# Will this change to a Trainium2 kernel pass its check?

The kernel runs 3 model parts in a row (starcoder3, gmlpb, pe) on the 8 cores of one Trainium2 chip. It is written with Tile and Bass and kept as a source tree under src/, which a build step joins into one file. The check builds it, runs it in the instruction-level simulator with the race detector on, and compares the outputs with a reference. The source before the change passes.

## The change

~~~diff
--- a/src/common/weave.py
+++ b/src/common/weave.py
@@ -23,8 +23,10 @@
                 mixed[u] = att.out_credit[before.bank] = k.ACT.mark(k.act.copy(out, psum))
         yield i
     return mixed
-def run(k, name, att, banks, iterations, it, mix):
+def run(k, name, att, banks, iterations, it, mix, before=None):
     with section(k, name):
+        if before:
+            before()
         for _ in range(iterations):
             next(it)
         att.over()
--- a/src/pe/layer.py
+++ b/src/pe/layer.py
@@ -47,8 +47,7 @@
         send_parts(k, meet, [(t, j) for t in range(TILES) for j in range(COLS)])
         high[0].write()
         owned.base(k, 0, lambda cols: m["gm_y"][0:48, :])
-        k.rest.sums(1)
-        warm(k, 4, "pe_parts")
+        warm(k, 6, "pe_parts")
         with section(k, "pe_mid"):
             sums, turns, spare = Ring([0, 1]), Ring([2, 3]), Ring([4])
             ready = owned.collect_attention(k, sums)
@@ -59,8 +58,8 @@
             spare.over(k)
         table(k, ACT.Gelu_apprx_tanh)
         meet.gather_turned(m["pe_h2"][:], m["pe_h2_own"])
+        k.rest.sums(5)
         owned.base(k, 1, lambda cols: m["pe_x4"][:, cols])
-        k.rest.sums(4)
     outs = recv + [one.all[:] for one in high[1:]] + [half[:] for half in halves]
     with meeting(k, outs, refills=False) as meet:
         for one in high[1:]:
--- a/src/starcoder3/attend.py
+++ b/src/starcoder3/attend.py
@@ -45,12 +45,14 @@
         if t == 1:
             which = (range(3), range(3, 6), ())[late % HEADS]
         work = [lambda mixed, j=j: project(self.k, self.parts, t, j, mixed[t]) for j in which]
+        if late % HEADS == 0:
+            work = [lambda mixed: None] * len(work) + work
         return queries + work + [self.extra.pop(0) for _ in range(min(2, len(self.extra)))]
     def mixed_out(self, t):
         psum = self.k.bank(OUT)[:, 0 : P * HEADS].rearrange("q (h t) -> q h t", h=HEADS)
         return self.k.mem["sc_mix"][:, :, P * t : P * t + P], psum
-    def run(self, name, iterations):
-        run_woven(self.k, name, self.att, self.banks, iterations, self.it, "sc_mix")
+    def run(self, name, iterations, before=None):
+        run_woven(self.k, name, self.att, self.banks, iterations, self.it, "sc_mix", before)
 def send(k, meet, tiles):
     for t in tiles:
         meet.scatter_rows(k.mem[f"sc_recv{t}"][:], k.mem[f"sc_part{t}"][:])
--- a/src/starcoder3/layer.py
+++ b/src/starcoder3/layer.py
@@ -16,7 +16,7 @@
 def first_loads(k):
     k.stream.send(loads.rows(k))
     k.side_stream.send([loads.affine(k)])
-    k.stream.send([load for g in range(4) for load in loads.w_kv(k, g)])
+    k.stream.send([load for g in range(4) for load in loads.w_kv(k, g)], max_dma_last_dim=1536)
     k.stream.send([loads.w_q(k, g) for g in range(4)], max_dma_last_dim=2304)
 def other_vectors(k):
     name, dmas = k.vec.loads(1, gm_loads.vectors(k) + pe_loads.vectors(k))
@@ -40,16 +40,15 @@
         ln1.tables(k)
     k.stream.hold(["sc_h1B1"])
     k.stream.send(loads.residual(k))
-    k.stream.send([loads.w_o(k, h) for h in range(3)] + [loads.w_up(k, g) for g in range(2)])
+    k.stream.send([loads.w_o(k, h) for h in range(3)] + [loads.w_up(k, g) for g in range(3)])
     other_vectors(k)
     for c in (A, B):
         residual.add_bias(k, c, "b_o")
-    k.queries = q.Queries(k)
-    k.queries.run()
 def attention(k):
-    m, woven = k.mem, attend.Woven(k, k.queries)
+    queries = q.Queries(k)
+    m, woven = k.mem, attend.Woven(k, queries)
     outs = [m[f"sc_recv{t}"][:] for t in range(TILES)] + [m[f"sc_h2{c.name}{half}"][:] for c in (A, B) for half in range(2)]
-    woven.run("sc_att0", 5)
+    woven.run("sc_att0", 5, queries.run)
     with meeting(k, outs) as meet:
         woven.run("sc_att0b", 3)
         attend.send(k, meet, [0])
@@ -59,7 +58,7 @@
         def sum_piece(mixed, j):
             residual.collect_piece(k, A, j, woven.banks)
         k.stream.hold(["sc_recv1"])
-        k.stream.send([loads.w_up(k, g) for g in range(2, 4)] + [loads.w_down(k, b) for b in range(3)])
+        k.stream.send([loads.w_up(k, 3)] + [loads.w_down(k, b) for b in range(3)])
         woven.run("sc_att1", 1)
         woven.extra = [lambda mixed, j=j: sum_piece(mixed, j) for j in range(COLS)]
         woven.parts.evacuate_by(("act",))
@@ -70,11 +69,12 @@
         woven.run("sc_att4", 1)
         parts = Parts(k, Ring(BANKS["rest"]), ("act",))
         def last_pieces(half):
-            attend.project(k, parts, TILES - 1, half)
+            for j in (range(2), range(2, 3))[half]:
+                attend.project(k, parts, TILES - 1, j)
             parts.banks.over(k)
         residual.turn_and_send(k, A, meet, BANKS["turn_a"], last_pieces)
         with section(k, "sc_att5"):
-            for j in range(2, COLS):
+            for j in range(3, COLS):
                 attend.project(k, parts, TILES - 1, j)
             parts.banks.over(k)
         attend.send(k, meet, range(3, TILES))
--- a/src/starcoder3/q.py
+++ b/src/starcoder3/q.py
@@ -1,5 +1,5 @@
 from src.common.arena import BANKS
-from src.common.order import Ring, section
+from src.common.order import Ring
 from src.common.rope import Rotation
 from src.common.rows import by_tile, natural
 from src.starcoder3.config import A, B, CHUNKS, HALF, HEADS, KT, P, PIECE, SCALE
@@ -33,16 +33,14 @@
         self.ready["k", c] = self.rotation.finish(out[:, c.cols], raw, None, cos[:, c.cols], sin[:, c.cols], by_tile)
     def run(self):
         k = self.k
-        with section(k, "sc_q"):
-            for head in range(HEADS):
-                products(k, head, A, range(HALF))
-            for head in range(HEADS):
-                k.over(self.start(head, A, products(k, head, A, range(HALF, KT))), bank_of(head, A))
-                if head:
-                    self.finish()
-            self.keys(A)
-            self.finish()
-            self.rotation.banks.over(k)
+        for head in range(HEADS):
+            products(k, head, A, range(HALF))
+        for head in range(HEADS):
+            k.over(self.start(head, A, products(k, head, A, range(HALF, KT))), bank_of(head, A))
+            if head:
+                self.finish()
+            else:
+                self.keys(A)
     def jobs(self, banks):
         def some(head, n):
             point = products(self.k, head, B, range(PIECE * n, PIECE * (n + 1)))
@@ -50,8 +48,8 @@
                 banks.free(self.start(head, B, point), at=head)
         order = [(0, 0), (0, 1), (1, 0)], [(1, 1), (2, 0), (2, 1)], [(0, 2), (0, 3)], [(1, 2), (1, 3)], [(2, 2), (2, 3)]
         jobs = [[lambda mixed, one=one: some(*one) for one in ones] for ones in order] + [[]]
-        for i in (3, 4, 5):
-            jobs[i].append(lambda mixed: self.finish())
-        jobs[4].append(lambda mixed: self.keys(B))
+        for i in (0, 3, 4, 5):
+            jobs[i].insert(0, lambda mixed: self.finish())
+        jobs[1].append(lambda mixed: self.keys(B))
         return jobs
 
~~~

## Review

The change moves the starcoder3 query pass into the section sc_att0, reorders its rotation finishes and keys, shifts weight loads and pe sums, and splits projections. This look opens the unchanged q.py: in what order do products, start, finish and keys run on the engines, and which banks do they use?

~~~text
$ cat -n src/starcoder3/q.py | sed -n '1,56p'
1	from src.common.arena import BANKS
2	from src.common.order import Ring, section
3	from src.common.rope import Rotation
4	from src.common.rows import by_tile, natural
5	from src.starcoder3.config import A, B, CHUNKS, HALF, HEADS, KT, P, PIECE, SCALE
6	def bank_of(head, chunk):
7	    return BANKS["queries"][head + HEADS * CHUNKS.index(chunk)]
8	def products(k, head, c, tiles):
9	    m, out = k.mem, by_tile(k.bank(bank_of(head, c))[:, 0 : c.size])
10	    for kt in tiles:
11	        w = m[f"sc_wq{kt // PIECE}"][:, kt % PIECE, P * head : P * head + P]
12	        moving = natural(m[f"sc_h1{c.name}{kt // HALF}"][:, :, kt % HALF, :], 0, c.n)
13	        product = k.pe.matmul(out, w, moving, start=kt == 0, stop=kt == KT - 1)
14	    return k.PE.mark(product)
15	class Queries:
16	    def __init__(self, k):
17	        self.k, self.raws, self.begun = k, Ring([f"sc_raw{i}" for i in range(3)]), []
18	        self.rotation = Rotation(k, "half_turn", self.raws, [f"sc_turn{i}" for i in range(4)], Ring(BANKS["rotation"]))
19	        self.ready = {}
20	    def start(self, head, c, product):
21	        k, psum = self.k, self.k.bank(bank_of(head, c))[:, 0 : c.size]
22	        _, point = self.rotation.start(psum, product, k.vec("sc_b_q", head), SCALE)
23	        self.begun.append((head, c, self.raws.at, point))
24	        return point
25	    def finish(self):
26	        m, (head, c, at, point) = self.k.mem, self.begun.pop(0)
27	        out, cos, sin = m["sc_q"][:, head, c.cols], m["sc_cos"][:, c.cols], m["sc_sin"][:, c.cols]
28	        raw = m[self.raws.buffers[at]][:, 0 : c.size]
29	        self.ready[head, c] = self.rotation.finish(out, raw, point, cos, sin, at=at)
30	    def keys(self, c):
31	        m = self.k.mem
32	        raw, out, cos, sin = natural(m["sc_k_raw"][:], c.first, c.n), m["sc_kT"], m["sc_cos"], m["sc_sin"]
33	        self.ready["k", c] = self.rotation.finish(out[:, c.cols], raw, None, cos[:, c.cols], sin[:, c.cols], by_tile)
34	    def run(self):
35	        k = self.k
36	        with section(k, "sc_q"):
37	            for head in range(HEADS):
38	                products(k, head, A, range(HALF))
39	            for head in range(HEADS):
40	                k.over(self.start(head, A, products(k, head, A, range(HALF, KT))), bank_of(head, A))
41	                if head:
42	                    self.finish()
43	            self.keys(A)
44	            self.finish()
45	            self.rotation.banks.over(k)
46	    def jobs(self, banks):
47	        def some(head, n):
48	            point = products(self.k, head, B, range(PIECE * n, PIECE * (n + 1)))
49	            if n == 3:
50	                banks.free(self.start(head, B, point), at=head)
51	        order = [(0, 0), (0, 1), (1, 0)], [(1, 1), (2, 0), (2, 1)], [(0, 2), (0, 3)], [(1, 2), (1, 3)], [(2, 2), (2, 3)]
52	        jobs = [[lambda mixed, one=one: some(*one) for one in ones] for ones in order] + [[]]
53	        for i in (3, 4, 5):
54	            jobs[i].append(lambda mixed: self.finish())
55	        jobs[4].append(lambda mixed: self.keys(B))
56	        return jobs
~~~

q.py line 3 imports src/common/rope.py, which likely holds the rotation that q.py uses. This look opens it: which tiles and rings does a rotation take at its start, and does finish release them in a fixed order?

~~~text
$ cat -n src/common/rope.py | sed -n '1,26p'
1	from src.common.kern import ACT, OP
2	class Rotation:
3	    def __init__(self, k, turn, raws, temps, banks):
4	        self.k, self.turn, self.raws, self.temps, self.banks = k, turn, raws, temps, banks
5	    def start(self, psum, ready, bias, scale):
6	        k = self.k
7	        raw = k.mem[self.raws.take(k.ACT)][:, 0 : psum.shape[-1]]
8	        k.ACT.wait(ready)
9	        return raw, k.ACT.mark(k.act.activation(raw, psum, ACT.Identity, bias=bias, scale=scale))
10	    def finish(self, out, raw, ready, cos, sin, view=lambda ap: ap, at=None):
11	        k, n = self.k, cos.shape[-1]
12	        bank = k.bank(self.banks.take(k.PE))[:, 0:n]
13	        k.PE.wait(ready)
14	        turned = k.PE.mark(k.pe.matmul(view(bank), k.mem[self.turn][:], raw, start=True, stop=True))
15	        self.temps = self.temps[2:] + self.temps[:2]
16	        t1, t2 = (k.mem[self.temps[i]][:, 0:n] for i in range(2))
17	        k.DVE.wait(ready)
18	        k.DVE.mark(k.dve.tensor_tensor(view(t1), raw, view(cos), OP.mult))
19	        k.DVE.wait(turned)
20	        free = k.DVE.mark(k.dve.tensor_tensor(t2, bank, sin, OP.mult))
21	        k.DVE.wait_own()
22	        self.banks.free(free)
23	        done = k.DVE.mark(k.dve.tensor_tensor(out, t1, t2, OP.add))
24	        if at is not None:
25	            self.raws.free([turned, free], at)
26	        return done
~~~

q.py line 2 imports Ring and section from src/common/order.py. This look opens it: how do Ring, its free and over calls, and section order the instructions, and what does each refuse?

~~~text
$ cat -n src/common/order.py | sed -n '1,49p'
1	from contextlib import contextmanager
2	class Line:
3	    def __init__(self, k, engine, name):
4	        self.k, self.engine, self.count = k, engine, 0
5	        self.sem = k.tc.alloc_semaphore(name)
6	    def mark(self, instruction):
7	        instruction.then_inc(self.sem, 1)
8	        self.count += 1
9	        return self, self.count, self.k.section_id
10	    def wait(self, *points):
11	        for point in points:
12	            if isinstance(point, list):
13	                self.wait(*point)
14	            elif point and point[2] == self.k.section_id:
15	                self.engine.wait_ge(point[0].sem, point[1])
16	    def wait_own(self):
17	        self.engine.wait_ge(self.sem, self.count)
18	class Ring:
19	    def __init__(self, buffers):
20	        self.buffers, self.credit, self.turn, self.at = list(buffers), [None] * len(buffers), 0, 0
21	    def take(self, writer):
22	        self.at = self.turn % len(self.buffers)
23	        self.turn += 1
24	        writer.wait(self.credit[self.at])
25	        return self.buffers[self.at]
26	    def free(self, points, at=None):
27	        self.credit[self.at if at is None else at] = points
28	    def over(self, k):
29	        for name, points in zip(self.buffers, self.credit):
30	            if points:
31	                k.over(points, name)
32	@contextmanager
33	def section(k, name):
34	    k.section_id += 1
35	    for line in k.lines:
36	        line.count = 0
37	    k.touched, k.listed, k.users, done = {}, {}, {}, {}
38	    with k.tc.tile_critical(name=name, done=done):
39	        yield
40	        unnamed = set(k.users) - {tensor[:].tensor.name for tensor in k.touched.values()}
41	        assert not unnamed, f"{unnamed} not named in the section: Tile would wait for everything"
42	        for name, tensor in k.touched.items():
43	            points = k.listed.get(name) or k.ends(tensor)
44	            for point in points:
45	                done.setdefault((point[0].sem, point[1]), []).append(tensor[:])
46	        for line in k.lines:
47	            if line.count:
48	                done.setdefault((line.sem, line.count), [])
49	    k.touched = k.listed = None
~~~

These lines show that a wait from another section is skipped by Line.wait, order.py line 14, and that finish takes a rotation bank, rope.py line 12. The change leaves the finish of head 2 of chunk A to job 0. What runs in an iteration of the weave, and when?

~~~text
$ cat -n src/common/weave.py | sed -n '1,33p'
1	from src.common.order import section
2	def weave(k, att, steps, heads, mixed_out, pieces, act_turns=lambda i: i % 3 == 2):
3	    mixed, n = {}, len(steps)
4	    for i in range(n + 2):
5	        work = list(pieces(i))
6	        for following in ([steps[0]] if i == 0 else []) + steps[i + 1 : i + 2]:
7	            att.begin(following)
8	        if i < n:
9	            att.middle(steps[i])
10	        for piece in work[: len(work) // 2]:
11	            piece(mixed)
12	        if 0 < i <= n:
13	            att.turn(steps[i - 1], act_turns(i))
14	        for piece in work[len(work) // 2 :]:
15	            piece(mixed)
16	        if i > 1:
17	            before = steps[i - 2]
18	            done = att.product(before)
19	            if before.last:
20	                u = (i - 2) // heads
21	                out, psum = mixed_out(u)
22	                k.ACT.wait(done)
23	                mixed[u] = att.out_credit[before.bank] = k.ACT.mark(k.act.copy(out, psum))
24	        yield i
25	    return mixed
26	def run(k, name, att, banks, iterations, it, mix):
27	    with section(k, name):
28	        for _ in range(iterations):
29	            next(it)
30	        att.over()
31	        banks.over(k)
32	        ends = [(line, line.count, k.section_id) for line in (k.PE, k.ACT) if line.count]
33	        k.over(ends, mix, *(bank for bank in att.outs if bank in k.touched))
~~~

The attention of starcoder3 now shares its section with the query pass. This look opens src/starcoder3/attend.py: on which iteration does each job run?

~~~text
$ cat -n src/starcoder3/attend.py | sed -n '1,57p'
1	from src.common.arena import BANKS
2	from src.common.attention import Attention, Tile
3	from src.common.order import Ring
4	from src.common.parts import Parts
5	from src.common.weave import run as run_woven
6	from src.common.weave import weave
7	from src.starcoder3.config import A, B, COLS, HEADS, P, TILES, WINDOW_TILES
8	OUT = BANKS["mixed"]
9	def query_tile(k, t, head, ready):
10	    m, first, chunk = k.mem, max(0, t - WINDOW_TILES + 1), A if t < B.first else B
11	    n, bank = t - first + 1, OUT
12	    return Tile(
13	        query=lambda: m["sc_q"][:, head, P * t : P * t + P],
14	        keys=lambda: m["sc_kT"][:, P * first : P * t + P],
15	        masks=[(n - 1, "causal")] + ([(0, "window")] if n == WINDOW_TILES else []),
16	        value=lambda j: m["sc_v"][:, first + j, :],
17	        n=n,
18	        out=lambda: k.bank(bank)[:, P * head : P * head + P],
19	        bank=bank,
20	        last=head == HEADS - 1,
21	        written=lambda: [ready[head, chunk], ready["k", chunk]],
22	    )
23	def project(k, parts, t, j, ready=None):
24	    m, cols = k.mem, slice(512 * j, 512 * j + 512)
25	    pairs = [(m["sc_mix"][:, h, P * t : P * t + P], m[f"sc_wo{h}"][:, cols]) for h in range(HEADS)]
26	    parts.group(f"sc_part{t}", m[f"sc_part{t}"][:, cols], pairs, ready)
27	class Woven:
28	    def __init__(self, k, queries):
29	        self.k, self.extra = k, []
30	        weights, turned = Ring([f"sc_p{i}" for i in range(3)]), Ring([f"sc_pT{i}" for i in range(3)])
31	        self.att = Attention(k, Ring(BANKS["scores"]), weights, turned, Ring(BANKS["turned"]), k.mem["small"])
32	        queries.rotation.banks = self.att.banks
33	        self.banks = Ring(BANKS["beside"])
34	        self.parts = Parts(k, self.banks)
35	        self.queries = queries.jobs(self.banks)
36	        steps = [query_tile(k, t, head, queries.ready) for t in range(TILES) for head in range(HEADS)]
37	        self.it = weave(k, self.att, steps, HEADS, self.mixed_out, self.pieces)
38	    def pieces(self, i):
39	        late = i - HEADS - 2
40	        queries = self.queries.pop(0) if self.queries else []
41	        if late < 0:
42	            return queries
43	        t, first = late // HEADS, 2 * (late % HEADS)
44	        which = range(first, first + 2)
45	        if t == 1:
46	            which = (range(3), range(3, 6), ())[late % HEADS]
47	        work = [lambda mixed, j=j: project(self.k, self.parts, t, j, mixed[t]) for j in which]
48	        return queries + work + [self.extra.pop(0) for _ in range(min(2, len(self.extra)))]
49	    def mixed_out(self, t):
50	        psum = self.k.bank(OUT)[:, 0 : P * HEADS].rearrange("q (h t) -> q h t", h=HEADS)
51	        return self.k.mem["sc_mix"][:, :, P * t : P * t + P], psum
52	    def run(self, name, iterations):
53	        run_woven(self.k, name, self.att, self.banks, iterations, self.it, "sc_mix")
54	def send(k, meet, tiles):
55	    for t in tiles:
56	        meet.scatter_rows(k.mem[f"sc_recv{t}"][:], k.mem[f"sc_part{t}"][:])
57	assert COLS == 6
~~~

The bank numbers decide whether the query pass and the attention share PSUM banks. This look opens src/common/arena.py: which banks belong to queries, rotation, scores, output and the others?

~~~text
$ cat -n src/common/arena.py | sed -n '1,42p'
1	import math
2	from concourse import mybir
3	from src.stages import WHEN
4	SLAB = 207 * 1024
5	BANKS = {
6	    "scores": (0, 1),
7	    "turned": (2, 3),
8	    "mixed": 4,
9	    "beside": (5, 6, 7),
10	    "first_norm": (0, 1, 2, 3, 4),
11	    "queries": (2, 3, 4, 5, 6, 7),
12	    "rotation": (0, 1),
13	    "turn_a": (1, 2, 3),
14	    "hidden": (0, 1, 2, 3, 4, 5),
15	    "sums_b": (6, 7),
16	    "turn_b": (0, 1, 6, 7),
17	    "low": (4, 5, 6),
18	    "rest": (6, 7),
19	}
20	class Placed:
21	    def __init__(self, name, handle, touch):
22	        self.name, self.handle, self.touch, self.shape = name, handle, touch, handle.shape
23	    def __getitem__(self, key):
24	        self.touch(self.name, self.handle)
25	        return self.handle[key]
26	class Arena:
27	    def __init__(self, nc, touch):
28	        self.nc, self.touch = nc, touch
29	        self.base = -(-nc.sbuf_base // 32) * 32
30	        nc.alloc_sbuf_tensor("arena", [128, SLAB], mybir.dt.uint8)
31	        self.placed, self.tensors = [], {}
32	    def place(self, name, shape, dtype, offset, life):
33	        size, life = math.prod(shape[1:]) * mybir.dt.size(dtype), (WHEN[life[0]], WHEN[life[1]])
34	        assert offset % 32 == 0 and offset + size <= SLAB, (name, offset, size)
35	        for other, at, length, lives in self.placed:
36	            apart = at + length <= offset or offset + size <= at or lives[1] < life[0] or life[1] < lives[0]
37	            assert apart, f"{name} {offset, size, life} meets {other} {at, length, lives}"
38	        self.placed.append((name, offset, size, life))
39	        handle = self.nc.alloc_sbuf_tensor_at(name, list(shape), dtype, offset=self.base + offset)
40	        self.tensors[name] = Placed(name, handle, self.touch)
41	    def __getitem__(self, name):
42	        return self.tensors[name]
~~~

The k.touched and k.listed in order.py lines 37 to 45 belong to the kernel object. This look opens src/common/kern.py: what do over, bank, ends and users record, and does over replace or add to an entry?

~~~text
$ cat -n src/common/kern.py | sed -n '1,53p'
1	from concourse import mybir
2	from src.common.arena import Arena
3	from src.common.order import Line
4	BF16, F32 = mybir.dt.bfloat16, mybir.dt.float32
5	OP, ACT = mybir.AluOpType, mybir.ActivationFunctionType
6	AX = mybir.AxisListType
7	CORES = 8
8	EVERYONE = [list(range(CORES))]
9	class Engine:
10	    def __init__(self, k, engine, line):
11	        self.k, self.engine, self.line = k, engine, line
12	    def __getattr__(self, name):
13	        method = getattr(self.engine, name)
14	        def call(*args, **kwargs):
15	            for operand in (*args, *kwargs.values()):
16	                if hasattr(operand, "tensor"):
17	                    self.k.users.setdefault(operand.tensor.name, set()).add(self.line)
18	            return method(*args, **kwargs)
19	        return call
20	class Kern:
21	    def __init__(self, tc, ins, outs):
22	        self.tc, self.nc, self.ins, self.outs = tc, tc.nc, ins, outs
23	        nc = tc.nc
24	        self.pid = nc.sync.partition_id()
25	        self.section_id, self.touched, self.listed, self.users = 0, None, None, {}
26	        self.mem = Arena(nc, self.touch)
27	        self.banks = [nc.alloc_psum_tensor(f"bank{i}", [128, 512], F32) for i in range(8)]
28	        engines = (("pe", nc.tensor), ("act", nc.scalar), ("dve", nc.vector), ("pool", nc.gpsimd))
29	        self.lines = [Line(self, engine, name + "_line") for name, engine in engines]
30	        self.PE, self.ACT, self.DVE, self.POOL = self.lines
31	        self.pe, self.act, self.dve, self.pool = (Engine(self, line.engine, line) for line in self.lines)
32	        self.sp = nc.sync
33	    def touch(self, name, tensor):
34	        if self.touched is not None:
35	            self.touched[name] = tensor
36	    def ends(self, tensor):
37	        lines = self.users.get(tensor[:].tensor.name, ())
38	        if not lines or any(not line.count for line in lines):
39	            lines = self.lines
40	        return [(line, line.count) for line in lines if line.count]
41	    def over(self, points, *names):
42	        points = points if isinstance(points, list) else [points]
43	        if all(point[2] == self.section_id for point in points):
44	            for name in names:
45	                self.listed[name] = points
46	    def affine(self, name, tiles):
47	        i = ("g_a", "b_a", "g_m", "b_m").index(name)
48	        return self.mem["sc_affine"][:, i, tiles.start : tiles.stop]
49	    def bank(self, i):
50	        self.touch(i, self.banks[i])
51	        return self.banks[i][:]
52	    def bank16(self, i):
53	        return self.bank(i).bitcast(BF16)
~~~

attend.py line 32 puts rotation on banks 2 and 3 before run, where q.py keeps head 0 and head 1 of A; arena.py lines 7 and 11 share these banks between "turned" and "queries". The next question is the detector: which library lines report a race, and do they cover PSUM accesses?

~~~text
$ grep -rnE '[Rr]ace.?[Dd]etect|data race|DataRace|race_detector' lib/concourse
(library or docs, not printed)
~~~

The section in order.py is a tile_critical with counts in done. This look asks which lines of docs describe tile_critical and its done counts.

~~~text
$ grep -rnE 'tile_critical|done=|done\b.*semaphore' docs
(library or docs, not printed)
~~~

The docs grep pointed to 02-tile.md lines 118 to 160 on section bodies. Its first words on line 118 were that a body is raw Bass. This look reads the page from there: does anything order two engines inside a body?

~~~text
$ cat -n docs/trainium-docs/programming-models/02-tile.md | sed -n '116,165p'
(library or docs, not printed)
~~~

PSUM accesses by two engines matter for banks 2 and 3. The library grep pointed to lib/concourse/race_detector.pyi line 112 for the class, with nothing yet on PSUM. This look asks which lines of that file name PSUM, reads and writes, or overlap.

~~~text
$ grep -rnE 'PSUM|psum|write|read|overlap' lib/concourse/race_detector.pyi
(library or docs, not printed)
~~~

race_detector.pyi has a PsumBankConflict for two engines that access the same 32-partition quadrant of one PSUM bank without an order. Which outcome does the check give for the unguarded banks 2 and 3?

## Verdict

1. The change builds Woven before the query pass runs. attend.py line 32 therefore sets the rotation ring to banks 2 and 3 (arena.py line 7) before run starts. Before, run used banks 0 and 1 (arena.py line 12).
2. The products of heads 0 and 1 of A lie in banks 2 and 3 (q.py line 7, arena.py line 11). ACT reads them in Rotation.start (rope.py line 9).
3. In the new run, keys(A) follows the start of head 0. Its take finds bank 2 with credit None, and ready is None (q.py line 33), so PE writes bank 2 with no wait for that ACT read. The k.over entry serves code after the section. Next, finish of head 0 takes bank 3, also without credit; its wait covers the start of head 0, while ACT may still read head 1 in bank 3.
4. Inside a section body Tile does not order the body's own instructions against each other, and the detector covers PSUM banks. This risk weighs most and likely fires.
5. Bank 4 is closed: finish of head 2 in job 0 waits for its start on PE (rope.py line 13) before the first product.
6. Piece ranges cover 0 to 5 once.
7. Open, weighed as unlikely: the split of w_kv at 1536.

Forecast: data race.

## The check

~~~text
tile_stack_starcoder3_gmlpb_pe.py: 50 modules, 1944 lines
E   concourse.bass_interp.WorkerRaceCondition: Worker process crashed during simulation: 1 (exit code 1), 2 (exit code 1), 3 (exit code 1), 4 (exit code 1), 5 (exit code 1), 6 (exit code 1)
E   Worker 1 raised bass_rust.PsumBankConflict: PSUM bank conflict (core 0): Activation READ(bank2) and the earlier PE WRITE(bank2) both use PSUM bank 2, partitions 0-31, and nothing orders them: the earlier instruction is PE instruction #323 and engine Activation is only synchronized with PE instructions through #322. Two engines may not access one 2048-byte PSUM bank within the same 32-partition quadrant at the same time, reads included and whether or not their bytes overlap (here partitions 0-127 on PE and 0-127 on Activation): the bank is one single-ported RAM per partition and the hardware does not arbitrate. On trn2 the NEFF runs to completion and NRT reports TRAINIUM_NC_ERROR_TYPE_PSUM_COLLISION (NRT_EXEC_COMPLETED_WITH_ERR, code 1004), a colliding read can return corrupted data and a colliding Activation or DVE write is mostly dropped; measured for every pairing of a PE write, an Activation read or write and a DVE read or write in one block, clean across quadrants and across banks. Order the two with a semaphore wait, or put them on different banks. (neuron-cc's scheduler fen
E   Prior Instruction I-965 :  PE Matmult wait:S[collective_2_88]>=16 out=[dt.float32@bank2_set:[[512, 128], [1, 256]]] in=[dt.bfloat16@timed_kernel/sc_k_raw_170_set:[[640, 128], [16, 2], [80, 8], [1, 16]], dt.bfloat16@timed_kernel/half_turn_100_set:[[128, 128], [1, 128]]] start_tensor_calc=True stop_tensor_calc=True tile_size=(128, 128) tile_position=(0, 0)  update:S[pe_line]++1 layer=timed_kernel
E   Current Instruction I-964 : ACT Activation wait:S[act_line]>=6 out=[dt.bfloat16@timed_kernel/sc_raw0_163_set:[[384, 128], [1, 256]]] in=[dt.float32@bank2_set:[[512, 128], [1, 256]], dt.float32@timed_kernel/vec0_104_set:[[128, 128], [1, 1]], 0.088388348, 0] func=ActivationFunctionType.Identity  update:S[act_line]++1 layer=timed_kernel
E   Prior WRITE AP: PhysicalAccessPattern(ap=[[512, 128], [1, 256]], offset=0, dtype=dt.float32, dynamic_ap_info=None, memref='bank2', memsetref='bank2_set', shape_register=None, bass_ap=None)
E   Current READ AP: PhysicalAccessPattern(ap=[[512, 128], [1, 256]], offset=0, dtype=dt.float32, dynamic_ap_info=None, memref='bank2', memsetref='bank2_set', shape_register=None, bass_ap=None)
E   Prior Instruction Traceback:
E     File "test_sim_stack_starcoder3_gmlpb_pe.py", line 1161, in test_tile_stack_starcoder3_gmlpb_pe
E       _rtest()
E     File "test_sim_stack_starcoder3_gmlpb_pe.py", line 867, in test_tile_stack_starcoder3_gmlpb_pe
E       _ret = tile_stack_starcoder3_gmlpb_pe_kernel(tc, ins, outs)
E     File "src/main.py:7, in tile_stack_starcoder3_gmlpb_pe_kernel
E       schedule__run(common_kern__Kern(tc, ins, outs))
E     File "src/schedule.py:17, in schedule__run
E       schedule__program(k)
E     File "src/schedule.py:25, in schedule__program
E       starcoder3_layer__attention(k)
E     File "src/starcoder3/layer.py:51, in starcoder3_layer__attention
E       woven.run("sc_att0", 5, queries.run)
E     File "src/starcoder3/attend.py:55, in run
E       common_weave__run(self.k, name, self.att, self.banks, iterations, self.it, "sc_mix", before)
E     File "src/common/weave.py:29, in common_weave__run
E       before()
E     File "src/starcoder3/q.py:43, in run
E       self.keys(starcoder3_config__A)
E     File "src/starcoder3/q.py:33, in keys
E       self.ready["k", c] = self.rotation.finish(out[:, c.cols], raw, None, cos[:, c.cols], sin[:, c.cols], common_rows__by_tile)
E     File "src/common/rope.py:14, in finish
E       turned = k.PE.mark(k.pe.matmul(view(bank), k.mem[self.turn][:], raw, start=True, stop=True))
E     File "src/common/kern.py:18, in call
E       return method(*args, **kwargs)
E   Current Instruction Traceback:
E     File "test_sim_stack_starcoder3_gmlpb_pe.py", line 1161, in test_tile_stack_starcoder3_gmlpb_pe
E       _rtest()
E     File "test_sim_stack_starcoder3_gmlpb_pe.py", line 867, in test_tile_stack_starcoder3_gmlpb_pe
E       _ret = tile_stack_starcoder3_gmlpb_pe_kernel(tc, ins, outs)
E     File "src/main.py:7, in tile_stack_starcoder3_gmlpb_pe_kernel
E       schedule__run(common_kern__Kern(tc, ins, outs))
E     File "src/schedule.py:17, in schedule__run
E       schedule__program(k)
...
E       return raw, k.ACT.mark(k.act.activation(raw, psum, common_kern__ACT.Identity, bias=bias, scale=scale))
E     File "src/common/kern.py:18, in call
E       return method(*args, **kwargs)
E   (The other workers' errors are in this exception's `raised`, and on stderr.)
1 failed
~~~

## Finding the cause

The run reported a PSUM bank conflict on bank 2 between the keys matmul of rope.py line 14 and the ACT activation of head 0, so the missing wait named earlier fired. Does handing the start points to the rotation ring as credits for banks 2 and 3 let the kernel pass?

The message names PE instruction 323, the keys product of rope.py line 14 reached from q.py lines 43 and 33, against the ACT activation that reads bank 2 into sc_raw0. attend.py sets queries.rotation.banks to the ring of banks 2 and 3 when Woven is built, and the change now builds Woven before queries.run. bank_of puts heads 0 and 1 of chunk A in the same banks 2 and 3. The ring holds credit None for both, and keys passes ready None, so PE writes bank 2 while ACT may still read head 0. The finish of head 0 would then write bank 3, waiting for the start of head 0 but not for that of head 1. Building Woven first in layer.py and moving keys(A) after head 0 set it off.

~~~diff
--- a/src/starcoder3/q.py
+++ b/src/starcoder3/q.py
@@ -36,7 +36,11 @@
         for head in range(HEADS):
             products(k, head, A, range(HALF))
         for head in range(HEADS):
-            k.over(self.start(head, A, products(k, head, A, range(HALF, KT))), bank_of(head, A))
+            bank, turns = bank_of(head, A), self.rotation.banks
+            point = self.start(head, A, products(k, head, A, range(HALF, KT)))
+            k.over(point, bank)
+            if bank in turns.buffers:
+                turns.free(point, at=turns.buffers.index(bank))
             if head:
                 self.finish()
             else:
~~~

The check likely passes. The keys product waits for the ACT read of bank 2, and the finish of head 0 waits for the ACT read of bank 3. The next takes find the DVE credits that finish leaves. Bank 4 is ordered by the finish of head 2. No further hazard is expected.

~~~text
tile_stack_starcoder3_gmlpb_pe.py: 50 modules, 1948 lines
Relative error of output 0 in the simulator: 5.286e-03
Relative error of output 1 in the simulator: 7.848e-03
Relative error of output 2 in the simulator: 8.344e-03
1 passed
~~~

## Why

The changed src/starcoder3/layer.py builds Woven before the query pass, so line 32 of src/starcoder3/attend.py has given the rotation banks 2 and 3, where the products of heads 0 and 1 of chunk A lie. Inside a tile_critical body Tile adds no waits between the body's own instructions (02-tile.md). keys(A), moved to directly after the start of head 0, found credit None and passed no ready point, so its PE matmul did not wait for the ACT read of head 0; the run stopped with PsumBankConflict on bank 2. The patch in src/starcoder3/q.py stores both start points as credits, and its run passed; no run isolates bank 3. Here the keys(A) rotation failed in a bank that ACT read in the same section, with neither credit nor ready point, and held with start points as credits or, before the change, in banks 0 and 1.

Read before the verdict: src/starcoder3/q.py:1-56, src/common/rope.py:1-26, src/common/order.py:1-49, src/common/weave.py:1-33, src/starcoder3/attend.py:1-57, src/common/arena.py:1-42, src/common/kern.py:1-53, docs/trainium-docs/programming-models/02-tile.md:116-165.
